# Will this change to a Trainium2 kernel pass its check?

The kernel runs 3 model parts in a row (qformer, siglip, santa) on the 8 cores of one Trainium2 chip. It is written with Tile and Bass and kept as a source tree under src/, which a build step joins into one file. The check builds it, runs it in the instruction-level simulator with the race detector on, and compares the outputs with a reference. The source before the change passes.

## The change

~~~diff
--- a/src/common/norm.py
+++ b/src/common/norm.py
@@ -33,5 +33,6 @@
     kit = s.kit
     if engine == "act":
         return s.op("act", after, kit.act.activation, out, in_, ACT.Identity, bias=stats.nm, scale=stats.rs)
-    return s.op("dve", after, kit.dve.tensor_scalar, out, in_, stats.mv[:, 0:1], stats.rs, ALU.subtract, ALU.mult)
+    call = s.engines[engine].tensor_scalar
+    return s.op(engine, after, call, out, in_, stats.mv[:, 0:1], stats.rs, ALU.subtract, ALU.mult)
 
--- a/src/common/stream.py
+++ b/src/common/stream.py
@@ -35,6 +35,8 @@
     return name, tensor, [(tensor[:, :, :], src.rearrange("(k p) n -> p k n", p=128))]
 def by_blocks(name, tensor, src):
     return name, tensor, [(tensor[:, :, :], src.rearrange("(p k) n -> p k n", p=128))]
+def column(tensor, dst, src):
+    return tensor, dst, src.rearrange("(p k) -> p k", p=128)
 def row(tensor, src, at=0):
     rows, n = tensor.shape[0], src.shape[0]
     src = src.unsqueeze(0)
--- a/src/qformer/config.py
+++ b/src/qformer/config.py
@@ -1,5 +1,6 @@
 DIM = 768
 TILES = DIM // 128
+NEXT = DIM + 384
 HALF = 128
 POSITIONS = 256
 HEAD = 64
--- a/src/qformer/fold.py
+++ b/src/qformer/fold.py
@@ -19,5 +19,8 @@
     first, second = plan.y0[:, CHUNKS[0]], plan.y0[:, CHUNKS[1]]
     stats = plan.stats.view(3, 32)
     root, _ = statistics(s, stats, [first, second, first], eps, [[rows[0]], [rows[1]], []])
-    return normalize(s, "dve", stats, plan.xn0[:, :], plan.y0[:, :], [root])
+    return [
+        normalize(s, "dve", stats, plan.xn0[:, : c.DIM], plan.y0[:, :], [root]),
+        normalize(s, "pool", stats, plan.xn0[:, c.DIM :], first, [root]),
+    ]
 
--- a/src/qformer/layer.py
+++ b/src/qformer/layer.py
@@ -145,8 +145,8 @@
         warm(s, 20, 1)
         done = fold.hand_over(s, plan, after.EPS, rows)
         s.keep(rows, plan.y0)
-        s.keep([done], plan.xn0)
-        s.banks([done], 0, 1, 5, 6)
+        s.keep(done, plan.xn0)
+        s.banks(done, 0, 1, 5, 6)
         s.rest(plan.parts, plan.rows, plan.y0, plan.g_m, plan.b_m, *plan.stats.tensors[:4])
         s.rest(consts.fold, consts.power, consts.zeros)
     stream.batch("w_down b of siglip", gate)
--- a/src/qformer/loads.py
+++ b/src/qformer/loads.py
@@ -1,4 +1,4 @@
-from src.common.stream import by_blocks, by_rows, row
+from src.common.stream import by_blocks, by_rows, column, row
 from src.qformer import config as c
 def early_vectors(kit, plan):
     ins = kit.ins
@@ -32,7 +32,7 @@
     return [(tensor, tensor[:, 0:1], src[0:128].unsqueeze(1)), (tensor, tensor[0:64, 1:2], src[128:192].unsqueeze(1))]
 def columns(ins, tensor, name):
     for i, kind in enumerate("gb"):
-        yield tensor, tensor[:, i, :], ins[f"qformer_{kind}_{name}"].rearrange("(p k) -> p k", p=128)
+        yield column(tensor, tensor[:, i, :], ins[f"qformer_{kind}_{name}"])
 def mix_rows(dst, src):
     grouped = src.rearrange("(g j) n -> j g n", j=c.COLS)
     pairs = src.rearrange("(j h r) n -> h r j n", h=2, r=c.COLS)
--- a/src/qformer/plan.py
+++ b/src/qformer/plan.py
@@ -73,8 +73,8 @@
                 "mixT2": bf(128, c.TILES, c.HALF),
                 "part": bf(128, c.DIM),
                 "parts": bf(128, c.DIM),
-                "xn0": bf(32, c.DIM),
-                "all_xn0": bf(128, 2, c.DIM),
+                "xn0": bf(32, c.NEXT),
+                "all_xn0": bf(128, 2, c.NEXT),
                 "y0": bf(32, c.DIM),
                 "all_y0": bf(128, 2, c.DIM),
             },
--- a/src/santa/attention.py
+++ b/src/santa/attention.py
@@ -3,16 +3,16 @@
 from src.santa import config as c
 LAST = slice(0, c.KEYS - 256)
 NEW = slice(64, 64 + c.BLOCK)
-def past_keys(s, plan, groups, banks, engine):
+def past_keys(s, plan, pairs, banks, engine):
     marks = []
-    for n, number in zip(groups, banks):
-        bank = s.kit.bf16(number)[:, : 3 * c.PAST].rearrange("p (b s) -> p b s", b=3)
-        moves = []
-        for i in range(3):
-            moves += [(bank[:, i, j * 128 : (j + 1) * 128], plan.k[:, 3 * n + i, j, :]) for j in range(2)]
-            moves.append((bank[:, i, 256:320], plan.k[0:64, 3 * n + i, 2, :]))
-        done = flips(s, moves)
-        marks.append(copy(s, engine, plan.kT[:, 3 * n : 3 * n + 3, : c.PAST], bank, [done]))
+    for m, number in zip(pairs, banks):
+        bank = s.kit.bf16(number)[:, : 5 * 128]
+        done = flips(s, [(bank[:, j * 128 : (j + 1) * 128], plan.k[:, m, j, :]) for j in range(5)])
+        for i in range(2):
+            out = plan.kT[:, 2 * m + i, : c.PAST].rearrange("p (n j) -> p j n", j=5)
+            in_ = bank.rearrange("p (j i n) -> p i j n", j=5, i=2)[:, i, :, :]
+            last = copy(s, engine, out, in_, [done])
+        marks.append(last)
     return marks
 def spread(s, plan):
     kit, thin = s.kit, c.THIN
@@ -52,7 +52,7 @@
         done = inverse(s, soft, slice(n, n + 1), [exps[n]], rows)
         shared = share(s, "dve", soft, n, p, [done], rows)
         cols = slice(128 * n, 128 * n + rows.stop)
-        moves = [(turned[:, j, cols], p[:, j * 128 : (j + 1) * 128]) for j in range(2)]
+        moves = [(turned[:, j, cols], p[:, j:256:2]) for j in range(2)]
         flipped = flips(s, [*moves, (turned[LAST, 2, cols], p[:, 256 : c.KEYS])], [shared])
     first = copy(s, "dve", plan.pT[:, 0:2, :], turned[:, 0:2, :], [flipped])
     last = copy(s, "act", plan.pT[LAST, 2, :], turned[LAST, 2, :], [flipped, first])
--- a/src/santa/layer.py
+++ b/src/santa/layer.py
@@ -6,16 +6,18 @@
 def columns(kit, plan, wires, received):
     with section(kit, "santa_project") as s:
         blank = s.op("pool", (), kit.pool.memset, plan.q[:, :, :], 0.0)
-        keys = attention.past_keys(s, plan, (2, 3), (0, 1), "act")
+        s.op("pool", (), kit.pool.tensor_copy, plan.norm[:, :, :], plan.norm16[:, :, :])
+        joined = project.join(s, plan)
+        keys = attention.past_keys(s, plan, (4, 5), (0, 1), "act")
         warm(s, 6, 4)
         project.start(s, plan)
         arrived = project.arrive(s, plan, received)
-        sent = project.project(s, plan, arrived)
+        sent = project.project(s, plan, arrived, joined)
         s.keep([sent], plan.sent)
         s.keep([blank], plan.q)
         s.banks(keys, 0, 1)
         s.banks([sent], 2, 4, 5, 6)
-        s.rest(received, plan.hT, plan.w, plan.b, plan.k, plan.kT, plan.pack.cols)
+        s.rest(received, plan.hT, plan.w, plan.w_kv, plan.b, plan.k, plan.kT, plan.norm, plan.norm16)
         s.rest(kit.consts.eye, kit.consts.ones, kit.consts.zeros)
     wires.post("qkv", [scatter(plan.received[:, :, :], plan.sent[:, :], "R (S b) n -> S b R n")])
 def attend(kit, plan, wires):
--- a/src/santa/loads.py
+++ b/src/santa/loads.py
@@ -1,23 +1,19 @@
-from src.common.stream import by_rows, row
+from src.common.stream import by_rows, column, row
 from src.santa import config as c
 def source(kit, plan):
     ins = kit.ins
-    for name, dst in (("k", plan.k), ("v", plan.v)):
-        past = ins[f"santa_{name}_past"]
-        pairs = past[:, 0, 0:256, :].rearrange("b (p j) e -> p b j e", j=2)
-        rest = past[:, 0, 256:320, :].rearrange("b s e -> s b e")
-        yield f"{name} of santa", dst, [(dst[:, :, 0:2, :], pairs), (dst[0:64, :, 2, :], rest)]
-    parts, at = [], 0
-    for name in ("w_q", "w_k", "w_v"):
-        src = ins["santa_" + name].rearrange("(k p) n -> p k n", p=128)
-        parts.append((plan.w[:, :, at : at + src.shape[2]], src))
-        at += src.shape[2]
-    yield "w_qkv of santa", plan.w, parts
+    k, v = (ins[f"santa_{name}_past"][:, 0, :, :] for name in "kv")
+    yield "k of santa", plan.k, [(plan.k[:, :, :, :], k.rearrange("(m i) (p j) e -> (i p) m j e", i=2, j=5))]
+    pairs, rest = v[:, 0:256, :].rearrange("b (p j) e -> p b j e", j=2), v[:, 256:320, :].rearrange("b s e -> s b e")
+    yield "v of santa", plan.v, [(plan.v[:, :, 0:2, :], pairs), (plan.v[0:64, :, 2, :], rest)]
+    blocks = lambda name: ins["santa_" + name].rearrange("(p k) n -> p k n", p=128)
+    yield "w_kv of santa", plan.w_kv, [(plan.w_kv[:, i, :, :], blocks(name)) for i, name in enumerate(("w_k", "w_v"))]
+    yield "w_q of santa", plan.w, [(plan.w[:, :, 0 : c.COLS], blocks("w_q"))]
     yield by_rows("w_o of santa", plan.w_o, ins["santa_w_o"])
 def late_vectors(kit, plan):
-    ins, pack = kit.ins, plan.pack
-    for name in ("g_a", "b_a"):
-        yield from pack.load_flat(name + " of santa", ins["santa_" + name])
+    ins = kit.ins
+    for i, name in enumerate(("g_a", "b_a")):
+        yield column(plan.norm16, plan.norm16[:, i, :], ins["santa_" + name])
     yield row(plan.b_o, ins["santa_b_o"])
     for name, at in (("b_q", 0), ("b_k", c.COLS), ("b_v", c.COLS + c.THIN)):
         yield row(plan.b, ins["santa_" + name], at=at)
--- a/src/santa/plan.py
+++ b/src/santa/plan.py
@@ -2,12 +2,13 @@
 from src.common.softmax import Soft
 from src.santa import config as c
 class Plan:
-    def __init__(self, kit, vec_at, pack):
+    def __init__(self, kit, vec_at):
         bf = lambda *shape: (list(shape), BF16)
         lay = kit.line_up
         for name, tensor in {
             **lay("a4", {"t_w": bf(128, c.TILES, c.COLS + 2 * c.THIN)}),
-            **lay("a3", {"t_k": bf(128, c.BLOCK, 3, 128), "t_v": bf(128, c.BLOCK, 3, 128)}),
+            **lay("a2", {"w_kv": bf(128, 2, c.TILES, c.THIN)}),
+            **lay("a3", {"t_k": bf(128, 6, 5, 128), "t_v": bf(128, c.BLOCK, 3, 128)}),
             **lay("act", {"t_kT": bf(128, c.BLOCK, c.KEYS), "t_w_o": bf(128, c.TILES, c.COLS)}),
             **lay("kv", {"t_hT": bf(128, c.TILES, c.ROWS), "t_q": bf(128, c.BLOCK, 32), "k_row": bf(c.BLOCK, 128)}),
             **lay("row", {"t_p": bf(128, 2, c.KEYS), "t_pT": bf(128, 3, c.BLOCK * c.HEADS)}),
@@ -20,16 +21,16 @@
                     "t_all_mix": bf(128, 8, c.HEADS * c.BLOCK),
                     "t_y2": bf(c.ROWS, c.COLS),
                 },
-                at=20352,
+                at=21504,
             ),
             **lay("out", {"t_all_y2": bf(c.ROWS, 8, c.COLS)}),
         }.items():
             setattr(self, name.removeprefix("t_"), tensor)
-        self.pack = pack
         rows = {"t_b": bf(1, c.COLS + 2 * c.THIN), "t_b_o": bf(1, c.COLS)}
+        rows |= {"t_norm16": bf(128, 2, c.TILES), "t_norm": ([128, 2, c.TILES], F32)}
         rows |= {"own": bf(2, 32), "far": bf(2, 6, c.BLOCK), "own32": ([2, 32], F32), "far32": ([2, 6, c.BLOCK], F32)}
-        self.b, self.b_o, self.own, self.far, self.own32, self.far32 = lay("vec", rows, vec_at).values()
-        self.soft = Soft(kit, "sa", "vec", vec_at + 1856, 128, 2)
+        self.b, self.b_o, self.norm16, self.norm, self.own, self.far, self.own32, self.far32 = lay("vec", rows, vec_at).values()
+        self.soft = Soft(kit, "sa", "vec", vec_at + 2048, 128, 2)
     def posts(self, before):
         return {
             "y1": [before.all_y1[:, :, :, :]],
--- a/src/santa/project.py
+++ b/src/santa/project.py
@@ -1,25 +1,27 @@
 from src.common.matmul import affine_col, chain, copy, flips
 from src.santa import config as c
-BANKS = (4, 5, 6)
-ORDER = (0, 3, 1, 2, 4, 9, 10, 5, 11, 6, 12, 7, 8, 13, 15, 14)
+PARTS = ((4, "dve", range(0, 5)), (5, "act", range(5, 10)), (6, "dve", range(10, 16)))
+ORDER = (0, 1, 5, 2, 3, 6, 4, 10, 7, 11, 12, 8, 13, 14, 9, 15)
 def start(s, plan):
     out, n = s.kit.f32(2)[: c.ROWS, : c.COLS + 2 * c.THIN], c.ROWS
     s.op("pe", (), s.kit.pe.matmul, out, s.kit.consts.ones[:, :n], plan.b[:, :], start=True, stop=False)
+def join(s, plan):
+    out = plan.w[:, :, c.COLS :].rearrange("p k (i n) -> p i k n", i=2)
+    return s.op("pool", (), s.kit.pool.tensor_copy, out, plan.w_kv[:, :, :, :])
 def arrive(s, plan, received):
-    kit, marks = s.kit, {}
-    spot = lambda t: kit.bf16(BANKS[t // 3])[:, t % 3 * 128 : t % 3 * 128 + c.ROWS]
-    rows = slice(0, c.ROWS)
-    flipped = [
-        flips(s, [(spot(t), received[rows, t * 128 : (t + 1) * 128]) for t in range(3 * n, 3 * n + 3)]) for n in range(3)
-    ]
-    for t in ORDER:
-        once = t % c.ONCE_TILES
-        cols = plan.pack.col("g_a of santa", t), plan.pack.col("b_a of santa", t)
-        engine = ("dve", "act", "dve")[once // 3]
-        marks[t] = affine_col(s, engine, plan.hT[:, t, :], spot(once), *cols, [flipped[once // 3]])
+    kit, marks, rows = s.kit, {}, slice(0, c.ROWS)
+    done = []
+    for bank, engine, tiles in PARTS:
+        spots = {t: kit.bf16(bank)[:, k * c.ROWS : (k + 1) * c.ROWS] for k, t in enumerate(tiles)}
+        done.append((spots, engine, flips(s, [(spot, received[rows, t :: c.TILES]) for t, spot in spots.items()])))
+    for spots, engine, flipped in done:
+        for t, spot in spots.items():
+            cols = plan.norm[:, 0, t : t + 1], plan.norm[:, 1, t : t + 1]
+            marks[t] = affine_col(s, engine, plan.hT[:, t, :], spot, *cols, [flipped])
     return marks
-def project(s, plan, arrived):
+def project(s, plan, arrived, joined):
     out = s.kit.f32(2)[: c.ROWS, : c.COLS + 2 * c.THIN]
-    done = chain(s, out, [(plan.hT[:, t, :], plan.w[:, t, :]) for t in ORDER], start=False, each=[arrived[t] for t in ORDER])
+    pairs = [(plan.hT[:, t, :], plan.w[:, t, :]) for t in ORDER]
+    done = chain(s, out, pairs, [joined], start=False, each=[arrived[t] for t in ORDER])
     return copy(s, "dve", plan.sent[:, :], out, [done])
 
--- a/src/schedule.py
+++ b/src/schedule.py
@@ -26,7 +26,7 @@
         kit.consts = Consts(kit)
         one = QformerPlan(kit)
         two = SiglipPlan(kit, one.end)
-        three = SantaPlan(kit, two.end, two.pack)
+        three = SantaPlan(kit, two.end)
         loads = [*qformer_source(kit, one), *siglip_source(kit, two), *santa_source(kit, three)]
         vectors = [*qformer_vectors(kit, one, two.pack), *siglip_vectors(kit, two), *santa_vectors(kit, three)]
         stream = Stream(kit, between(loads, vectors, "w_co", "w_v of siglip"))
--- a/src/siglip/attention.py
+++ b/src/siglip/attention.py
@@ -4,16 +4,16 @@
 DIMS = slice(0, c.HEAD)
 UNITS = [(h, i) for h in range(c.HEADS) for i in range(2)]
 def arrive(s, plan, received):
-    kit, flipped, marks = s.kit, [], []
-    banks = (0, 5, 6, 7, 3, 4)
-    for t, bank in enumerate(banks):
-        spots = kit.bf16(bank)[:, 0:256]
-        cut = slice(t * 128, (t + 1) * 128)
-        flipped.append(flips(s, [(spots[:, i * 128 : (i + 1) * 128], received[:, i, cut]) for i in range(2)]))
-    for t in range(c.TILES):
-        once, engine = t % c.ONCE_TILES, ("dve", "act")[t % 2]
-        cols = plan.pack.col("g_a", t), plan.pack.col("b_a", t)
-        marks.append(affine_col(s, engine, plan.hT[:, t, :], kit.bf16(banks[once])[:, 0:256], *cols, [flipped[once]]))
+    kit, columns, marks = s.kit, plan.norm_a, []
+    banks = (0, 5, 0, 5, 6, 7, 6, 7, 3)
+    spots = [kit.bf16(bank)[:, t // 2 % 2 * 256 : t // 2 % 2 * 256 + 256] for t, bank in enumerate(banks)]
+    flipped = []
+    for t, spot in enumerate(spots):
+        flipped.append(flips(s, [(spot[:, i * 128 : (i + 1) * 128], received[:, i, t :: c.TILES]) for i in range(2)]))
+    for t, spot in enumerate(spots):
+        last = max(k for k in range(c.TILES) if banks[k] == banks[t])
+        cols = columns[:, 0, t : t + 1], columns[:, 1, t : t + 1]
+        marks.append(affine_col(s, ("dve", "act")[t % 2], plan.hT[:, t, :], spot, *cols, [flipped[last]]))
     return marks
 def project(s, plan, arrived):
     kit, pack = s.kit, plan.pack
@@ -25,7 +25,7 @@
     q_out = [add_col(s, "dve", plan.q[:, h, :], q[:, h * 256 : (h + 1) * 256], pack.col("b_q", h, DIMS), [q_done], c.SCALE) for h in range(2)]
     k_out = []
     for h, engine in enumerate(("act", "dve")):
-        done = chain(s, k[h], pairs(plan.w_k, h), arrived[-2:])
+        done = chain(s, k[h], pairs(plan.w_k, h))
         k_out.append(add_col(s, engine, plan.k[:, h, :], k[h], pack.col("b_k", h, DIMS), [done]))
     rows = lambda i: [(plan.hT[:, t, i * 128 : (i + 1) * 128], plan.w_v[:, t, :]) for t in range(c.TILES)]
     chain(s, v[:, 0 : c.COLS], rows(0))
--- a/src/siglip/config.py
+++ b/src/siglip/config.py
@@ -1,7 +1,6 @@
 DIM = 1152
 TILES = DIM // 128
 ONCE = 768
-ONCE_TILES = ONCE // 128
 HALF = 128
 POSITIONS = 256
 HEAD = 72
@@ -14,12 +13,11 @@
 SCALE = 0.11785113
 EPS = 1e-6
 PACKED = {
-    **dict.fromkeys(("g_a", "b_a", "g_m", "b_m", "b_up of siglip"), 9),
+    **dict.fromkeys(("g_m", "b_m", "b_up of siglip"), 9),
     "b_q": 2,
     "b_k": 2,
     "b_v": 2,
     "b_up": 6,
-    **dict.fromkeys(("g_a of santa", "b_a of santa"), 16),
 }
 def hidden(m):
     return min(128, HIDDEN - m * 128)
--- a/src/siglip/fold.py
+++ b/src/siglip/fold.py
@@ -21,5 +21,8 @@
         seen = s.op("dve", rows, kit.dve.bn_stats, entry, chunk)
     again = s.op("dve", [seen], kit.dve.tensor_copy, st[:, 0:12], st[:, 12:24])
     root = finish_statistics(s, stats, eps, again)
-    return normalize(s, "dve", stats, plan.xn3[:, :], plan.y1[0:16, :], [root])
+    return [
+        normalize(s, "dve", stats, plan.xn3[:, : c.DIM], plan.y1[0:16, :], [root]),
+        normalize(s, "pool", stats, plan.xn3[:, c.DIM :], plan.y1[0:16, :TWICE], [root]),
+    ]
 
--- a/src/siglip/layer.py
+++ b/src/siglip/layer.py
@@ -7,6 +7,7 @@
 from src.siglip import config as c
 def attend(kit, plan, wires, stream, received):
     with section(kit, "siglip_attention") as s:
+        s.op("pool", (), kit.pool.tensor_copy, plan.norm_a[:, :, :], plan.norm_a16[:, :, :])
         warm(s, 14, 0)
         arrived = attention.arrive(s, plan, received)
         gate = s.gate(arrived[0])
@@ -21,7 +22,8 @@
         s.banks([evacuated[1]], 3)
         s.banks([exps[3]], 7, 0)
         s.rest(received, plan.hT, plan.w_q, plan.w_k, plan.w_v, plan.q, plan.k, plan.v, plan.p, plan.pT)
-        s.rest(plan.pack.cols, *plan.soft.tensors, kit.consts.eye, kit.consts.zeros, kit.consts.spill)
+        s.rest(plan.norm_a, plan.norm_a16, plan.pack.cols, *plan.soft.tensors)
+        s.rest(kit.consts.eye, kit.consts.zeros, kit.consts.spill)
     stream.batch("w_o of siglip", gate)
     thin = scatter(plan.all_b[:, :], plan.mix_b[:, :, :], "R i S n -> S (R i) n")
     wires.post("mix3", [scatter(plan.all_a[:, :, :], plan.mix_a[:, :, :], "R p S n -> S p R n"), thin])
@@ -52,21 +54,21 @@
         s.rest(all_y0, plan.x, plan.x1, plan.xn, plan.hmT, plan.hid, plan.all_a, plan.all_b, plan.w_o, plan.w_up, plan.w_down)
         s.rest(plan.b_o, plan.b_down, plan.pack.cols, *plan.stats.tensors)
         s.rest(*kit.consts.close, *kit.consts.quarter, kit.consts.zeros, kit.consts.spill)
-    stream.batch("w_qkv of santa", gate)
+    stream.batch("w_q of santa", gate)
     wires.post("parts3", [scatter(plan.parts[:, :], plan.part[:, :], "R (S r) n -> S (R r) n")])
 def hand_over(kit, plan, wires, next_plan):
     with section(kit, "siglip_fold") as s:
-        keys = keys_ahead.past_keys(s, next_plan, (0, 1), (6, 7), "act")
+        keys = keys_ahead.past_keys(s, next_plan, (0, 1, 2, 3), (6, 7, 1, 5), "act")
         rows = fold.rows(s, plan, (3, 4, 2))
         warm(s, 16, 0)
         done = fold.hand_over(s, plan, after.EPS, rows)
         wide = fold.widen(s, plan, rows)
-        s.keep([done], plan.xn3)
+        s.keep(done, plan.xn3)
         s.keep(rows, plan.y1)
         s.keep([wide], plan.y1_wide)
         s.banks(rows, 3, 4, 2)
-        s.banks([done], 0)
-        s.banks(keys, 6, 7)
+        s.banks(done, 0)
+        s.banks(keys, 6, 7, 1, 5)
         s.rest(plan.parts, plan.y1, next_plan.k, next_plan.kT, *plan.stats.tensors[:4])
         s.rest(kit.consts.fold, kit.consts.eye, kit.consts.power, kit.consts.zeros)
     wires.post("xn3", [gather(plan.all_xn3[:, :], plan.xn3[:, :], "R r n -> S (R r) n")])
--- a/src/siglip/loads.py
+++ b/src/siglip/loads.py
@@ -1,9 +1,9 @@
-from src.common.stream import by_rows, row
+from src.common.stream import by_blocks, by_rows, column, row
 from src.siglip import config as c
 def source(kit, plan):
     ins = kit.ins
     for name in ("w_q", "w_k", "w_v"):
-        yield by_rows(f"{name} of siglip", getattr(plan, name), ins["siglip_" + name])
+        yield by_blocks(f"{name} of siglip", getattr(plan, name), ins["siglip_" + name])
     yield by_rows("w_up of siglip", plan.w_up, ins["siglip_w_up"])
     down, full = ins["siglip_w_down"], (c.HIDDEN_TILES - 1) * 128
     part = lambda a, b: (plan.w_down[:, a:b, :], down[a * 128 : b * 128, :].rearrange("(k p) n -> p k n", p=128))
@@ -18,7 +18,9 @@
     ins, pack = kit.ins, plan.pack
     for name in ("b_q", "b_k"):
         yield pack.load(name, ins["siglip_" + name].rearrange("(h d) -> h d", h=c.HEADS))
-    for name in ("b_v", "g_a", "b_a", "g_m", "b_m"):
+    for i, name in enumerate(("g_a", "b_a")):
+        yield column(plan.norm_a16, plan.norm_a16[:, i, :], ins["siglip_" + name])
+    for name in ("b_v", "g_m", "b_m"):
         yield from pack.load_flat(name, ins["siglip_" + name])
     yield from pack.load_flat("b_up of siglip", ins["siglip_b_up"])
     for name in ("b_o", "b_down"):
--- a/src/siglip/plan.py
+++ b/src/siglip/plan.py
@@ -26,16 +26,18 @@
             **lay("kv", {"s_xn": bf(128, c.DIM), "hmT": bf(128, c.TILES, c.HALF), "s_hid": bf(128, c.HIDDEN_TILES, c.HALF)}),
             **lay("row", {"x": bf(128, c.ONCE), "x1": bf(128, c.DIM)}),
             **lay("wire", {"s_mix_a": bf(128, 8, c.HALF), "s_mix_b": bf(c.THIN, 8, c.HALF), "s_all_a": bf(128, 8, c.HALF),
-                           "s_all_b": bf(128, c.HALF), "s_part": bf(128, c.DIM), "s_parts": bf(128, c.DIM)}, at=20352),
-            **lay("wire", {"xn3": bf(16, c.DIM), "all_xn3": bf(128, c.DIM), "x2_cols": bf(128, 256),
+                           "s_all_b": bf(128, c.HALF), "s_part": bf(128, c.DIM), "s_parts": bf(128, c.DIM)}, at=21504),
+            **lay("wire", {"xn3": bf(16, 2048), "all_xn3": bf(128, 2048), "x2_cols": bf(128, 256),
                            "y1_wide": bf(16, 2048), "y1": bf(32, c.DIM)}),
         }.items():
             setattr(self, name.removeprefix("s_"), tensor)
         self.all_y1 = kit.nc.dram_tensor("all_y1", [2, 8, 16, c.DIM], BF16)
         self.pack = Pack(kit, "pack", vec_at, c.PACKED)
         at = vec_at + Pack.size(sum(c.PACKED.values()))
-        self.b_o, self.b_down = lay("vec", {"s_b_o": bf(1, c.DIM), "s_b_down": bf(1, c.DIM)}, at).values()
-        at += 2 * 2 * c.DIM
+        vectors = {"s_b_o": bf(1, c.DIM), "s_b_down": bf(1, c.DIM)}
+        vectors |= {"s_norm_a16": bf(128, 2, c.TILES), "s_norm_a": ([128, 2, c.TILES], F32)}
+        self.b_o, self.b_down, self.norm_a16, self.norm_a = lay("vec", vectors, at).values()
+        at += 2 * 2 * c.DIM + 64 + 96
         self.soft = Soft(kit, "ss", "vec", at, 128, 4)
         self.stats = Stats(kit, "sn", "vec", at + Soft.size(4), 128, 6)
         self.end = at + Soft.size(4) + Stats.size(6)
~~~

## Review

Nothing has been printed yet beyond the change itself. Which files make up the source tree under src/, so that the placement of memory, the sections and the wires can be found?

~~~text
$ wc -l src/*
    1 src/NAME
  206 src/build.py
   48 src/common/arena.py
   47 src/common/consts.py
   62 src/common/exchange.py
   17 src/common/kit.py
   45 src/common/matmul.py
   20 src/common/mesh.py
   36 src/common/norm.py
   49 src/common/order.py
   23 src/common/softmax.py
   41 src/common/stream.py
   35 src/common/vectors.py
    6 src/main.py
   58 src/qformer/close.py
   15 src/qformer/config.py
   59 src/qformer/cross.py
   22 src/qformer/fold.py
  158 src/qformer/layer.py
   43 src/qformer/loads.py
   27 src/qformer/mlp.py
  108 src/qformer/plan.py
   86 src/qformer/selfattn.py
   34 src/qformer/source.py
   66 src/santa/attention.py
   12 src/santa/close.py
   15 src/santa/config.py
   47 src/santa/layer.py
   23 src/santa/loads.py
   50 src/santa/plan.py
   24 src/santa/project.py
   80 src/schedule.py
   71 src/siglip/attention.py
   40 src/siglip/close.py
   25 src/siglip/config.py
   24 src/siglip/fold.py
   77 src/siglip/layer.py
   25 src/siglip/loads.py
   29 src/siglip/mlp.py
   49 src/siglip/plan.py
 1903 total
~~~

The list shows 40 files, with placement likely in src/common/arena.py and the three plan.py files. What does src/qformer/plan.py place in wire, now that xn0 and all_xn0 widen?

~~~text
$ cat -n src/qformer/plan.py | sed -n '1,80p'
1	from src.common.arena import BF16, F32
2	from src.common.norm import Stats
3	from src.common.softmax import Soft
4	from src.qformer import config as c
5	class Plan:
6	    def __init__(self, kit):
7	        bf = lambda *shape: (list(shape), BF16)
8	        lay = kit.line_up
9	        for name, tensor in lay(
10	            "act",
11	            {
12	                "xs": bf(128, 2, c.DIM),
13	                "x": bf(128, c.DIM),
14	                "xqT": bf(128, c.TILES, c.HALF),
15	                "w_q": bf(128, c.TILES, c.COLS),
16	                "w_k": bf(128, c.TILES, c.COLS),
17	                "w_v": bf(128, c.TILES, c.COLS),
18	                "xsT": bf(128, c.TILES, c.POSITIONS),
19	                "q_a": bf(128, c.HALF),
20	                "q_b": bf(64, c.HALF),
21	                "k_a": bf(128, c.POSITIONS),
22	                "k_b": bf(64, c.POSITIONS),
23	                "v": bf(128, 2, c.COLS),
24	                "p": bf(128, c.HEADS, c.POSITIONS),
25	                "pT": bf(128, c.HEADS * 2, c.HALF),
26	            },
27	        ).items():
28	            setattr(self, name, tensor)
29	        wide = {"cp": bf(128, c.HEADS, c.SOURCE), "cpT": bf(128, c.HEADS * 8, c.HALF)}
30	        self.cp, self.cpT = lay("act", wide, at=3 * c.DIM * 2).values()
31	        self.mem = kit.place("mem", "a0", 0, [128, 4, c.SOURCE_DIM])
32	        self.memT = kit.place("memT", "a1", 0, [128, c.SOURCE_TILES, c.OWN])
33	        self.w_ck, self.w_cv, self.w_o, self.w_co = lay(
34	            "a2",
35	            {
36	                "w_ck": bf(128, c.SOURCE_TILES, c.COLS),
37	                "w_cv": bf(128, c.SOURCE_TILES, c.COLS),
38	                "w_o": bf(128, c.TILES, c.DIM),
39	                "w_co": bf(128, c.TILES, c.DIM),
40	            },
41	        ).values()
42	        self.w_up, self.w_down = lay("a3", {"w_up": bf(128, c.TILES, c.HIDDEN), "w_down": bf(128, c.TILES, c.DIM)}).values()
43	        self.ck_a, self.ck_b, self.cv = lay(
44	            "kv", {"ck_a": bf(128, 2, c.OWN), "ck_b": bf(64, 2, c.OWN), "cv": bf(128, 8, c.COLS)}
45	        ).values()
46	        self.w_cq, self.mixT, self.xn, self.x1T, self.x2T, self.hid, self.cq_a, self.cq_b = lay(
47	            "row",
48	            {
49	                "w_cq": bf(128, c.TILES, c.COLS),
50	                "mixT": bf(128, c.TILES, c.HALF),
51	                "xn": bf(128, c.DIM),
52	                "x1T": bf(128, c.TILES, c.HALF),
53	                "x2T": bf(128, c.TILES, c.HALF),
54	                "hid": bf(128, c.TILES, c.HALF),
55	                "cq_a": bf(128, c.HALF),
56	                "cq_b": bf(64, c.HALF),
57	            },
58	        ).values()
59	        (self.rows,) = lay("act", {"rows0": ([32, c.DIM], F32)}, at=12288).values()
60	        self.wire(kit)
61	        self.vectors(kit)
62	    def wire(self, kit):
63	        bf = lambda *shape: (list(shape), BF16)
64	        placed = kit.line_up(
65	            "wire",
66	            {
67	                "mix1_a": bf(128, c.HALF),
68	                "mix1_b": bf(64, c.HALF),
69	                "all1_a": bf(128, 8, c.HALF),
70	                "all1_b": bf(64, 8, c.HALF),
71	                "mix2_a": bf(128, c.HALF),
72	                "mix2_b": bf(64, c.HALF),
73	                "mixT2": bf(128, c.TILES, c.HALF),
74	                "part": bf(128, c.DIM),
75	                "parts": bf(128, c.DIM),
76	                "xn0": bf(32, c.DIM),
77	                "all_xn0": bf(128, 2, c.DIM),
78	                "y0": bf(32, c.DIM),
79	                "all_y0": bf(128, 2, c.DIM),
80	            },
~~~

In wire, all_y0 now ends at 21248. The change passes lists of marks to keep and banks, and further tensors to rest. How does src/common/order.py track accesses, and what do keep, banks, rest, op and gate do with their marks?

~~~text
$ cat -n src/common/order.py | sed -n '1,49p'
1	from contextlib import contextmanager
2	ENGINES = ("pe", "act", "dve", "pool")
3	RING = 4
4	VECTORS = 3
5	class Lines:
6	    def __init__(self, tc):
7	        names = [*ENGINES, *(f"load{k}" for k in range(RING)), *(f"vec{k}" for k in range(VECTORS))]
8	        self.semaphores = {name: tc.alloc_semaphore(name) for name in names}
9	        self.gate, self.opened = tc.alloc_semaphore("gate"), 0
10	def whole(tensor):
11	    return tensor[tuple(slice(None) for _ in tensor.shape)]
12	class Section:
13	    def __init__(self, kit, lines, done):
14	        self.kit, self.lines, self.done = kit, lines, done
15	        self.count, self.reached = {}, {}
16	        self.engines = {"pe": kit.pe, "act": kit.act, "dve": kit.dve, "pool": kit.pool, "sp": kit.sp}
17	    def mark(self, line, ins, by=1):
18	        ins.then_inc(self.lines[line], by)
19	        self.count[line] = self.count.get(line, 0) + by
20	        return line, self.count[line]
21	    def wait(self, engine, *marks):
22	        for mark in marks:
23	            line, n = mark
24	            if self.reached.get((engine, line), 0) < n:
25	                self.engines[engine].wait_ge(self.lines[line], n)
26	                self.reached[engine, line] = n
27	    def op(self, engine, after, call, *args, **kwargs):
28	        self.wait(engine, *after)
29	        return self.mark(engine, call(*args, **kwargs))
30	    def gate(self, *marks):
31	        self.wait("pool", *marks)
32	        lines = self.kit.lines
33	        self.kit.pool.nop().then_inc(lines.gate, 1)
34	        lines.opened += 1
35	        return lines.opened
36	    def keep(self, marks, *tensors):
37	        for line, n in marks:
38	            self.done.setdefault((self.lines[line], n), []).extend(whole(t) for t in tensors)
39	    def rest(self, *tensors):
40	        self.keep([*self.count.items()], *tensors)
41	    def banks(self, marks, *numbers):
42	        self.keep(marks, *(self.kit.arena.banks[k] for k in numbers))
43	@contextmanager
44	def section(kit, name):
45	    done = {}
46	    with kit.tc.tile_critical(name=name, done=done):
47	        s = Section(kit, kit.lines.semaphores, done)
48	        yield s
49	        s.rest()
~~~

In src/common/order.py, wait_ge is called in Section.wait alone. The change drops a wait on the k chains. What do the chains in src/siglip/attention.py wait for, and which banks do they write while affine_col may still read transposes?

~~~text
$ cat -n src/siglip/attention.py | sed -n '1,71p'
1	from src.common.matmul import add_col, affine_col, chain, copy, flips
2	from src.common.softmax import expo, inverse, peak, share
3	from src.siglip import config as c
4	DIMS = slice(0, c.HEAD)
5	UNITS = [(h, i) for h in range(c.HEADS) for i in range(2)]
6	def arrive(s, plan, received):
7	    kit, flipped, marks = s.kit, [], []
8	    banks = (0, 5, 6, 7, 3, 4)
9	    for t, bank in enumerate(banks):
10	        spots = kit.bf16(bank)[:, 0:256]
11	        cut = slice(t * 128, (t + 1) * 128)
12	        flipped.append(flips(s, [(spots[:, i * 128 : (i + 1) * 128], received[:, i, cut]) for i in range(2)]))
13	    for t in range(c.TILES):
14	        once, engine = t % c.ONCE_TILES, ("dve", "act")[t % 2]
15	        cols = plan.pack.col("g_a", t), plan.pack.col("b_a", t)
16	        marks.append(affine_col(s, engine, plan.hT[:, t, :], kit.bf16(banks[once])[:, 0:256], *cols, [flipped[once]]))
17	    return marks
18	def project(s, plan, arrived):
19	    kit, pack = s.kit, plan.pack
20	    head = lambda h: slice(h * c.HEAD, (h + 1) * c.HEAD)
21	    pairs = lambda w, h: [(w[:, t, head(h)], plan.hT[:, t, :]) for t in range(c.TILES)]
22	    q, k, v = kit.f32(1)[DIMS, :], [kit.f32(b)[DIMS, 0:256] for b in (2, 4)], kit.f32(3)
23	    for h in range(c.HEADS):
24	        q_done = chain(s, q[:, h * 256 : (h + 1) * 256], pairs(plan.w_q, h), each=None if h else arrived)
25	    q_out = [add_col(s, "dve", plan.q[:, h, :], q[:, h * 256 : (h + 1) * 256], pack.col("b_q", h, DIMS), [q_done], c.SCALE) for h in range(2)]
26	    k_out = []
27	    for h, engine in enumerate(("act", "dve")):
28	        done = chain(s, k[h], pairs(plan.w_k, h), arrived[-2:])
29	        k_out.append(add_col(s, engine, plan.k[:, h, :], k[h], pack.col("b_k", h, DIMS), [done]))
30	    rows = lambda i: [(plan.hT[:, t, i * 128 : (i + 1) * 128], plan.w_v[:, t, :]) for t in range(c.TILES)]
31	    chain(s, v[:, 0 : c.COLS], rows(0))
32	    scored = score(s, plan, q_out[1], k_out)
33	    v_done = chain(s, v[:, c.COLS : 2 * c.COLS], rows(1))
34	    return q_out, k_out, v_done, scored
35	def score(s, plan, q_out, k_out):
36	    units = []
37	    for (h, i), bank in zip(UNITS, (5, 6, 7, 0)):
38	        out, q = s.kit.f32(bank)[:, 0:256], plan.q[:, h, i * 128 : (i + 1) * 128]
39	        units.append((out, s.op("pe", [q_out, k_out[h]], s.kit.pe.matmul, out, q, plan.k[:, h, :], start=True, stop=True)))
40	    return units
41	def attend(s, plan, scored, v_done):
42	    kit, soft, p = s.kit, plan.soft, plan.p
43	    pad = s.op("pool", (), kit.pool.memset, plan.v[:, :, c.HEAD : 2 * c.HEAD], 0.0)
44	    tops = [peak(s, soft, slice(n, n + 1), out, [mark]) for n, (out, mark) in enumerate(scored)]
45	    exps = [expo(s, soft, n, p[:, n, :], out, [tops[n]]) for n, (out, _) in enumerate(scored)]
46	    heads = plan.v[:, :, :].rearrange("p i (g d) -> p i g d", g=3)[:, :, 0::2, :]
47	    v_out = copy(s, "act", heads, kit.f32(3)[:, : 2 * c.COLS].rearrange("p (i h d) -> p i h d", i=2, h=2), [v_done])
48	    turned = []
49	    for n, (h, i) in enumerate(UNITS):
50	        done = inverse(s, soft, slice(n, n + 1), [exps[n]])
51	        shared = share(s, "dve", soft, n, p[:, n, :], [done])
52	        tiles = kit.bf16((1, 2, 5, 6)[n])[:, 0:256].rearrange("p (k n) -> p k n", k=2)
53	        flipped = flips(s, [(tiles[:, kt, :], p[:, n, kt * 128 : (kt + 1) * 128]) for kt in range(2)], [shared])
54	        turned.append(copy(s, "act" if n % 2 else "dve", plan.pT[:, h, :, i * 128 : (i + 1) * 128], tiles, [flipped]))
55	    wide, thin = kit.f32(4)[:, 0:256], kit.f32(3)[: c.THIN, 0:256]
56	    s.wait("pe", pad, v_out)
57	    pairs = lambda h, cols: [(plan.v[:, kt, cols], plan.pT[:, h, kt, :]) for kt in range(2)]
58	    chain(s, wide, pairs(0, slice(0, 128)), turned[0:2], stop=False)
59	    chain(s, wide, pairs(1, slice(c.HEAD, c.HEAD + 128)), turned[2:4], start=False)
60	    mixed = chain(s, thin, pairs(1, slice(c.HEAD + 128, 3 * c.HEAD)))
61	    return turned, exps, mixed
62	def send_copies(s, plan, mixed):
63	    kit, pack, rows = s.kit, plan.pack, slice(0, c.THIN)
64	    pair = lambda t, n: t[:n, 0:2, :].rearrange("p i n -> p (i n)")
65	    a = add_col(s, "dve", pair(plan.mix_a, 128), kit.f32(4)[:, 0:256], pack.col("b_v", 0), [mixed])
66	    b = add_col(s, "act", pair(plan.mix_b, c.THIN), kit.f32(3)[rows, 0:256], pack.col("b_v", 1, rows), [mixed])
67	    marks = []
68	    for tensor, first, n in ((plan.mix_a, a, 128), (plan.mix_b, b, c.THIN)):
69	        rest = tensor[:, 2:8, :].rearrange("p (c i) n -> p c (i n)", i=2)
70	        marks.append(copy(s, "dve", rest, pair(tensor, n).unsqueeze(1).to_broadcast([n, 3, 256]), [first]))
71	    return (a, b), marks
~~~

The change passes new arguments to copy, flips, chain and affine_col. What do these helpers in src/common/matmul.py wait for and return?

~~~text
$ cat -n src/common/matmul.py | sed -n '1,45p'
1	from concourse import mybir
2	ALU = mybir.AluOpType
3	ACT = mybir.ActivationFunctionType
4	def chain(s, out, pairs, after=(), start=True, stop=True, each=None):
5	    s.wait("pe", *after)
6	    last = len(pairs) - 1
7	    for i, (lhs_t, rhs) in enumerate(pairs):
8	        if each:
9	            s.wait("pe", each[i])
10	        ins = s.kit.pe.matmul(out, lhs_t, rhs, start=start and i == 0, stop=stop and i == last)
11	    return s.mark("pe", ins)
12	def flips(s, moves, after=()):
13	    s.wait("pe", *after)
14	    eye = s.kit.consts.eye
15	    for out, in_ in moves:
16	        rows = in_.shape[0]
17	        ins = s.kit.pe.transpose(out, in_, eye[:rows, :rows])
18	    return s.mark("pe", ins)
19	def spread(s, out, row, n, start=True):
20	    return s.op("pe", (), s.kit.pe.matmul, out, row, s.kit.consts.ones[:, :n], start=start, stop=False)
21	def add_col(s, engine, out, in_, col, after=(), scale=None):
22	    if engine == "act":
23	        return s.op("act", after, s.kit.act.activation, out, in_, ACT.Identity, bias=col)
24	    call = s.engines[engine].tensor_scalar
25	    if scale is None:
26	        return s.op(engine, after, call, out, in_, col, None, ALU.add)
27	    return s.op(engine, after, call, out, in_, col, scale, ALU.add, ALU.mult)
28	def preload(s, func):
29	    spill = s.kit.consts.spill[:, :]
30	    return s.op("act", (), s.kit.act.activation, spill, s.kit.consts.zeros[:, 0:1], func)
31	def warm(s, n, bank):
32	    kit = s.kit
33	    for _ in range(n):
34	        ins = kit.pe.matmul(kit.f32(bank), kit.consts.zeros[:, :128], kit.consts.zeros[:, :], start=True, stop=True)
35	    return s.mark("pe", ins)
36	def affine_col(s, engine, out, in_, gain, bias, after=()):
37	    if engine == "act":
38	        return s.op("act", after, s.kit.act.activation, out, in_, ACT.Identity, bias=bias, scale=gain)
39	    return s.op(engine, after, s.engines[engine].tensor_scalar, out, in_, gain, bias, ALU.mult, ALU.add)
40	def copy(s, engine, out, in_, after=(), scale=None):
41	    if scale is not None and engine != "act":
42	        return s.op(engine, after, s.engines[engine].tensor_scalar, out, in_, scale, None, ALU.mult)
43	    if engine == "act":
44	        return s.op("act", after, s.kit.act.activation, out, in_, ACT.Copy, scale=1.0 if scale is None else scale)
45	    return s.op(engine, after, s.engines[engine].tensor_copy, out, in_)
~~~

The answer is that the copies into norm_a and norm discard their pool marks, while arrive gives affine_col flipped as its sole mark; other open hazards: PSUM banks 0 and 5-7 reuse, dropped k wait, wire overlap. Where does existing code copy, list and read norm_a?

~~~text
$ grep -rnE 'norm_a|norm_c|norm16|columns\(' src
src/schedule.py:52:        santa.columns(kit, three, wires, two.all_xn3)
src/qformer/selfattn.py:31:    k_a_done = columns(k_a, plan.w_k, A, plan.xsT, each=[turned[0]] * 3 + [turned[1]] * 3)
src/qformer/selfattn.py:32:    k_b_done = columns(k_b, plan.w_k, B, plan.xsT)
src/qformer/selfattn.py:34:    columns(q[LOW, 128:256], plan.w_q, B, plan.xqT, after=[xq], stop=False)
src/qformer/selfattn.py:35:    q_done = columns(q[:, 0:128], plan.w_q, A, plan.xqT)
src/qformer/layer.py:44:        s.op("pool", (), kit.pool.tensor_copy, plan.norm_a[:, :, :], plan.norm_a16[:, :, :])
src/qformer/layer.py:51:        s.rest(plan.memT, plan.w_ck, plan.b_ck, plan.norm_a, plan.norm_a16)
src/qformer/layer.py:65:        normed = close.norm(s, plan, FIRST, (0, 3), projected, plan.x1T, plan.norm_a, fill)
src/qformer/layer.py:75:        s.rest(plan.norm_a, *plan.stats.tensors, kit.consts.eye, kit.consts.power)
src/qformer/layer.py:82:        s.op("pool", (), kit.pool.tensor_copy, plan.norm_c[:, :, :], plan.norm_c16[:, :, :])
src/qformer/layer.py:106:        s.rest(plan.b_cq, plan.b_cv, plan.norm_c, plan.norm_c16, *plan.soft.tensors, kit.consts.eye, kit.consts.zeros, kit.consts.spill)
src/qformer/layer.py:119:        normed = close.norm(s, plan, rows, (2, 3), projected, plan.x2T, plan.norm_c, lambda: warm(s, 14, 5))
src/qformer/layer.py:134:        s.rest(plan.b_co, plan.b_down, pack.cols, plan.norm_c, *plan.stats.tensors, *consts.close, *consts.quarter)
src/qformer/plan.py:99:        items |= dict.fromkeys(("norm_a16", "norm_c16"), ([128, 2, c.TILES], BF16))
src/qformer/plan.py:100:        items |= dict.fromkeys(("norm_a", "norm_c"), ([128, 2, c.TILES], F32))
src/qformer/loads.py:6:    cols = [part for name in ("b_v", "b_ck") for part in head_columns(getattr(plan, name), ins["qformer_" + name])]
src/qformer/loads.py:7:    return rows("b_q", "b_k"), [*cols, *rows("b_o"), *columns(ins, plan.norm_a16, "a")]
src/qformer/loads.py:24:        yield from head_columns(getattr(plan, name), kit.ins["qformer_" + name])
src/qformer/loads.py:30:    yield from columns(ins, plan.norm_c16, "c")
src/qformer/loads.py:31:def head_columns(tensor, src):
src/qformer/loads.py:33:def columns(ins, tensor, name):
src/santa/layer.py:6:def columns(kit, plan, wires, received):
~~~

The answer is that qformer copies norm_a at line 44 of src/qformer/layer.py, lists it by rest at line 51 and reads it around line 65. Order inside a section rests on explicit waits as far as src/common/order.py shows. Does the library's tile_critical add waits between the instructions of one block?

~~~text
$ grep -rnE tile_critical lib/concourse
(library or docs, not printed)
~~~

Section waits are not yet shown to be complemented by automatic ones. What do the docs say on critical blocks and on the ordering inside them?

~~~text
$ grep -rnE 'tile_critical|critical' docs
(library or docs, not printed)
~~~

The docs grep pointed to 02-tile.md lines 118 to 155 for critical sections. Do they state that Tile adds no waits inside a body, and what does done change?

~~~text
$ cat -n docs/trainium-docs/programming-models/02-tile.md | sed -n '114,158p'
(library or docs, not printed)
~~~

By lines 118 and 153 of the Tile page, Tile puts no waits between one instruction of a body and another; in a section with done=, as src/common/order.py opens them, it makes a body instruction wait for what came earlier on the tensors that this instruction accesses. The change removes packed vectors and reads norm_a and norm instead. How did src/common/vectors.py order the conversion of a packed column?

~~~text
$ cat -n src/common/vectors.py | sed -n '1,35p'
1	from src.common.arena import F32
2	from src.common.matmul import copy, flips
3	class Pack:
4	    def __init__(self, kit, name, at, rows):
5	        self.kit, self.row, n = kit, {}, 0
6	        for vector, count in rows.items():
7	            self.row[vector] = n
8	            n += count
9	        self.n = n
10	        self.rows = kit.place(f"{name}_rows", "vec", at, [n, 128])
11	        self.cols = kit.place(f"{name}_cols", "vec", at + 256, [128, n], F32)
12	    @staticmethod
13	    def size(rows):
14	        return 256 + (4 * rows + 31) // 32 * 32
15	    def load(self, vector, src, row=0, at=0):
16	        r = self.row[vector] + row
17	        rows, width = src.shape
18	        return self.rows, self.rows[r : r + rows, at : at + width], src
19	    def load_flat(self, vector, src):
20	        full = src.shape[0] // 128
21	        yield self.load(vector, src[: full * 128].rearrange("(a b) -> a b", b=128))
22	        if src.shape[0] % 128:
23	            yield self.load(vector, src[full * 128 :].unsqueeze(0), row=full)
24	    def clear(self, s):
25	        s.keep([s.op("pool", (), self.kit.pool.memset, self.rows[:, :], 0.0)], self.rows)
26	    def turn(self, s, bank):
27	        turned = self.kit.bf16(bank)[:, : self.n]
28	        flipped = flips(s, [(turned, self.rows[:, :])])
29	        done = copy(s, "dve", self.cols[:, :], turned, [flipped])
30	        s.keep([flipped], self.rows)
31	        s.keep([done], self.cols)
32	        s.banks([done], bank)
33	    def col(self, vector, k=0, parts=slice(0, 128)):
34	        c = self.row[vector] + k
35	        return self.cols[parts, c : c + 1]
~~~

The change widens xn0 and xn3 before they are posted. How does src/common/exchange.py send a post and wait for it?

~~~text
$ cat -n src/common/exchange.py | sed -n '1,62p'
1	from concourse import mybir
2	from concourse.libnrt import PhysicalAddress, get_dma_mask_from_physical, logical_to_physical_core_id
3	from src.common.mesh import CORES
4	GROUP = [list(range(CORES))]
5	NODE = 128
6	class Exchange:
7	    def __init__(self, kit, posts):
8	        self.kit, self.posts = kit, posts
9	        shared = [ap for aps in posts.values() for ap in aps]
10	        self.context = kit.tc.collective(replica_groups=GROUP, shared_outs=shared, sems=len(posts))
11	        self.cc = self.context.__enter__()
12	        self.slots = dict(zip(posts, self.cc.sems, strict=True))
13	    def post(self, name, sends):
14	        total = 0
15	        for kind, dst, src, pattern, sizes in sends:
16	            form = {kind: pattern, "sizes": sizes}
17	            total += self.cc.remote_dma_broadcast_einops(dst, src, remote_sem=self.slots[name], **form)
18	        self.cc.wait_inc(self.slots[name], total, acquire=list(self.posts[name]))
19	    def swap(self, name, sends):
20	        for arm in self.kit.tc.SwitchCoreId([mybir.EngineType.Pool], n=NODE):
21	            route = self.route(arm.logical, arm.logical ^ 1)
22	            for dst, src in sends:
23	                self.cc.remote_dma(dst, src, remote_sem=self.slots[name], **route)
24	            total = len(sends) * engines(route)
25	        self.cc.wait_inc(self.slots[name], total, acquire=list(self.posts[name]))
26	    def to_half(self, name, sends):
27	        slot, sent = self.slots[name], self.slots[name + " sent"]
28	        for arm in self.kit.tc.SwitchCoreId([mybir.EngineType.Pool], n=NODE):
29	            rank = arm.logical % CORES
30	            done = total = 0
31	            for other in sorted(range(rank % 2, CORES, 2), key=lambda o: o // 4 == rank // 4):
32	                route = self.route(arm.logical, arm.logical - rank + other)
33	                for dst, src in sends(rank // 2):
34	                    self.cc.remote_dma(dst, src, remote_sem=slot, local_sem=sent, **route)
35	                    done += engines(route)
36	                total += len(sends(other // 2)) * engines(self.route(arm.logical - rank + other, arm.logical))
37	            sources = [src for _, src in sends(rank // 2)]
38	            self.cc.wait_inc(sent, done, acquire_for_writing=sources, block_collective=True)
39	            self.cc.wait_inc(slot, total, acquire=list(self.posts[name]))
40	    def to_first(self, name, sends):
41	        slot = self.slots[name]
42	        for arm in self.kit.tc.SwitchCoreId([mybir.EngineType.Pool], n=NODE):
43	            rank = arm.logical % CORES
44	            for dst, src in sends(rank):
45	                self.cc.remote_dma(dst, src, remote_sem=slot, **self.route(arm.logical, arm.logical - rank))
46	            if rank == 0:
47	                total = sum(len(sends(r)) * engines(self.route(r, 0)) for r in range(CORES))
48	                self.cc.wait_inc(slot, total, acquire=list(self.posts[name]))
49	    @staticmethod
50	    def route(here, there):
51	        source, target = logical_to_physical_core_id(here), logical_to_physical_core_id(there)
52	        address = PhysicalAddress.from_phys(target)
53	        mask = get_dma_mask_from_physical(source, target)
54	        return {"pid": address.pnc, "routing_id": address.rid, "dma_engine_mask": mask}
55	    def close(self):
56	        self.context.__exit__(None, None, None)
57	def engines(route):
58	    return bin(route["dma_engine_mask"]).count("1")
59	def gather(dst, src, pattern, **sizes):
60	    return "repeat", dst, src, pattern, sizes
61	def scatter(dst, src, pattern, **sizes):
62	    return "rearrange", dst, src, pattern, sizes
~~~

Which engine holds a collective's wait_inc, since that may bear on how late the Pool copy into norm_a runs against the read?

~~~text
$ grep -rnE 'wait_inc.{0,160}(GpSimd|Pool|gpsimd|engine)|(GpSimd|Pool|gpsimd).{0,120}wait_inc|block_collective' lib/concourse/tile.py
(library or docs, not printed)
~~~

The answer is that a wait_inc on one of a collective's own semaphores (not a kept one), without block_collective=True, executes nothing itself (Exchange.post in src/common/exchange.py uses that default), so Pool likely copies early, yet no wait orders the copy before the read. What does the check report for the changed kernel?

## Verdict

1. The change replaces packed gain and bias columns by norm_a and norm, which Pool copies from norm_a16 and norm16 inside siglip_attention and santa_project.
2. Before, Pack.turn wrote pack.cols and kept its mark (vectors.py 29-31). The qformer copy at layer.py 44 is listed by rest at 51, ahead of its reader at 65.
3. Now both copies discard their marks. Both arrive functions give affine_col only PE transpose marks, and Section.op waits for just those (order.py 27-29). PE's warm and flips wait for no mark of the Pool copy. The joined mark reaches only PE, after affine_col. Tile adds no waits between the instructions of a body. DVE and ACT therefore read norm_a and norm unordered with Pool's write: this should fire.
4. PSUM: affine_col waits for the last flip in its bank; the first q chain waits for all arrived marks, so the dropped k wait is covered.
5. Memory: all_y0 ends at 21248, below 21504. y1 at 12800-15104 lies over all_xn0. With done=, Tile takes two tensors as aliases if alloc_sbuf_tensor_at put them on common bytes under different names (02-tile.md 154; a handle built by hand is none), and it orders accesses to them, save among the instructions of one body.
6. Permutations: p*9+t and p*16+t match the column loads and by_blocks.
7. Open: the detector's method and Pool's simulated timing were not read; a late copy would be a bad read. An early copy is likely, giving a data race.

Forecast: data race.

## The check

~~~text
tile_stack_qformer_siglip_santa.py: 38 modules, 1751 lines
E   concourse.bass_interp.WorkerRaceCondition: Worker process crashed during simulation: 1 (exit code 1), 2 (exit code 1), 3 (exit code 1), 5 (exit code 1), 6 (exit code 1), 7 (exit code 1), 8 (exit code 1)
E   Worker 1 raised bass_rust.RaceCondition: Single-core race (core 0)
E   READ(timed_kernel/s_norm_a_211) without proper synchronization with prior op WRITE(timed_kernel/s_norm_a_211) which is Pool instruction #27, but this READ is only synchronized with Pool instructions through #26.
E   Prior Instruction I-2850 :  PL TensorCopy out=[dt.float32@timed_kernel/s_norm_a_211_set:[[18, 128], [1, 18]]] in=[dt.bfloat16@timed_kernel/s_norm_a16_210_set:[[18, 128], [1, 18]]]  update:S[pool]++1 layer=timed_kernel
E   Current Instruction I-2884 : DVE TensorScalarPtr wait:S[DMAHOSTGEN2_88]>=32 out=[dt.bfloat16@timed_kernel/hT_184_set:[[2304, 128], [1, 256]]] in=[dt.bfloat16@bank0_set:[[1024, 128], [1, 256]], dt.float32@timed_kernel/s_norm_a_211_set:[[18, 128], [1, 1]], dt.float32@timed_kernel/s_norm_a_211_set+9:[[18, 128], [1, 1]]] op0=AluOpType.mult reverse0=False op1=AluOpType.add reverse1=False apply_transpose=False is_tensor_scalar_addr=False is_scalar_tensor_tensor=False is_tensor_tensor_scan=False negate_second_output=False  update:S[dve]++1 layer=timed_kernel
E   Prior WRITE AP: PhysicalAccessPattern(ap=[[18, 128], [1, 18]], offset=0, dtype=dt.float32, dynamic_ap_info=None, memref='timed_kernel/s_norm_a_211', memsetref='timed_kernel/s_norm_a_211_set', shape_register=None, bass_ap=None)
E   Current READ AP: PhysicalAccessPattern(ap=[[18, 128], [1, 1]], offset=0, dtype=dt.float32, dynamic_ap_info=None, memref='timed_kernel/s_norm_a_211', memsetref='timed_kernel/s_norm_a_211_set', shape_register=None, bass_ap=None)
E   Shadow view of prior WRITE:830
E   Shadow view of current READ:847
E   Prior Instruction Traceback:
E     File "test_sim_stack_qformer_siglip_santa.py", line 1161, in test_tile_stack_qformer_siglip_santa
E       _rtest()
E     File "test_sim_stack_qformer_siglip_santa.py", line 867, in test_tile_stack_qformer_siglip_santa
E       _ret = tile_stack_qformer_siglip_santa_kernel(tc, ins, outs)
E     File "src/main.py:6, in tile_stack_qformer_siglip_santa_kernel
E       schedule__run(tc, ins, outs)
E     File "src/schedule.py:45, in schedule__run
E       siglip_layer__attend(kit, two, wires, stream, one.all_xn0)
E     File "src/siglip/layer.py:10, in siglip_layer__attend
E       s.op("pool", (), kit.pool.tensor_copy, plan.norm_a[:, :, :], plan.norm_a16[:, :, :])
E     File "src/common/order.py:29, in op
E       return self.mark(engine, call(*args, **kwargs))
E   Current Instruction Traceback:
E     File "test_sim_stack_qformer_siglip_santa.py", line 1161, in test_tile_stack_qformer_siglip_santa
E       _rtest()
E     File "test_sim_stack_qformer_siglip_santa.py", line 867, in test_tile_stack_qformer_siglip_santa
E       _ret = tile_stack_qformer_siglip_santa_kernel(tc, ins, outs)
E     File "src/main.py:6, in tile_stack_qformer_siglip_santa_kernel
E       schedule__run(tc, ins, outs)
E     File "src/schedule.py:45, in schedule__run
E       siglip_layer__attend(kit, two, wires, stream, one.all_xn0)
E     File "src/siglip/layer.py:12, in siglip_layer__attend
E       arrived = siglip_attention__arrive(s, plan, received)
E     File "src/siglip/attention.py:16, in siglip_attention__arrive
E       marks.append(common_matmul__affine_col(s, ("dve", "act")[t % 2], plan.hT[:, t, :], spot, *cols, [flipped[last]]))
E     File "src/common/matmul.py:39, in common_matmul__affine_col
E       return s.op(engine, after, s.engines[engine].tensor_scalar, out, in_, gain, bias, common_matmul__ALU.mult, common_matmul__ALU.add)
E     File "src/common/order.py:29, in op
E       return self.mark(engine, call(*args, **kwargs))
E   caused by RuntimeError: in instruction I-2884: OpDebugInfo(OpDebugInfoData { op_name: None, tensorizer_id: None, filename: Some("tile_stack_qformer_siglip_santa.py"), lineno: Some(213), bass_funcname: Some("common_order__Section.op"), kernel_name: Some("test_tile_stack_qformer_siglip_santa:timed_kernel"), 
E   (The other workers' errors are in this exception's `raised`, and on stderr.)
1 failed
~~~

## Finding the cause

The result shows the RaceCondition: DVE reads norm_a at src/siglip/attention.py 16 without a wait for Pool instruction 27. The copy of norm in src/santa/layer.py discards its mark likewise. Does passing both copy marks to affine_col remove the race, and does the check then pass?

The message names a WRITE of s_norm_a by Pool instruction 27, a TensorCopy issued at src/siglip/layer.py 10, and a DVE TensorScalarPtr read of it at src/siglip/attention.py 16. The reader is synchronized with Pool through instruction 26 alone, one short of the copy. The changed line 10 discards the mark of s.op, and arrive gives affine_col the PE transpose mark flipped[last] as its sole mark, while PE has no wait for the copy there. Tile adds no waits between the instructions of a tile_critical body. The change also copies norm16 into norm in the santa_project section and discards that mark, and affine_col in src/santa/project.py waits for flipped alone, so DVE and ACT have the same gap there.

~~~diff
--- a/src/santa/layer.py
+++ b/src/santa/layer.py
@@ -6,12 +6,12 @@
 def columns(kit, plan, wires, received):
     with section(kit, "santa_project") as s:
         blank = s.op("pool", (), kit.pool.memset, plan.q[:, :, :], 0.0)
-        s.op("pool", (), kit.pool.tensor_copy, plan.norm[:, :, :], plan.norm16[:, :, :])
+        widened = s.op("pool", (), kit.pool.tensor_copy, plan.norm[:, :, :], plan.norm16[:, :, :])
         joined = project.join(s, plan)
         keys = attention.past_keys(s, plan, (4, 5), (0, 1), "act")
         warm(s, 6, 4)
         project.start(s, plan)
-        arrived = project.arrive(s, plan, received)
+        arrived = project.arrive(s, plan, received, widened)
         sent = project.project(s, plan, arrived, joined)
         s.keep([sent], plan.sent)
         s.keep([blank], plan.q)
--- a/src/santa/project.py
+++ b/src/santa/project.py
@@ -8,7 +8,7 @@
 def join(s, plan):
     out = plan.w[:, :, c.COLS :].rearrange("p k (i n) -> p i k n", i=2)
     return s.op("pool", (), s.kit.pool.tensor_copy, out, plan.w_kv[:, :, :, :])
-def arrive(s, plan, received):
+def arrive(s, plan, received, widened):
     kit, marks, rows = s.kit, {}, slice(0, c.ROWS)
     done = []
     for bank, engine, tiles in PARTS:
@@ -17,7 +17,7 @@
     for spots, engine, flipped in done:
         for t, spot in spots.items():
             cols = plan.norm[:, 0, t : t + 1], plan.norm[:, 1, t : t + 1]
-            marks[t] = affine_col(s, engine, plan.hT[:, t, :], spot, *cols, [flipped])
+            marks[t] = affine_col(s, engine, plan.hT[:, t, :], spot, *cols, [widened, flipped])
     return marks
 def project(s, plan, arrived, joined):
     out = s.kit.f32(2)[: c.ROWS, : c.COLS + 2 * c.THIN]
--- a/src/siglip/attention.py
+++ b/src/siglip/attention.py
@@ -3,7 +3,7 @@
 from src.siglip import config as c
 DIMS = slice(0, c.HEAD)
 UNITS = [(h, i) for h in range(c.HEADS) for i in range(2)]
-def arrive(s, plan, received):
+def arrive(s, plan, received, widened):
     kit, columns, marks = s.kit, plan.norm_a, []
     banks = (0, 5, 0, 5, 6, 7, 6, 7, 3)
     spots = [kit.bf16(bank)[:, t // 2 % 2 * 256 : t // 2 % 2 * 256 + 256] for t, bank in enumerate(banks)]
@@ -13,7 +13,7 @@
     for t, spot in enumerate(spots):
         last = max(k for k in range(c.TILES) if banks[k] == banks[t])
         cols = columns[:, 0, t : t + 1], columns[:, 1, t : t + 1]
-        marks.append(affine_col(s, ("dve", "act")[t % 2], plan.hT[:, t, :], spot, *cols, [flipped[last]]))
+        marks.append(affine_col(s, ("dve", "act")[t % 2], plan.hT[:, t, :], spot, *cols, [widened, flipped[last]]))
     return marks
 def project(s, plan, arrived):
     kit, pack = s.kit, plan.pack
--- a/src/siglip/layer.py
+++ b/src/siglip/layer.py
@@ -7,9 +7,9 @@
 from src.siglip import config as c
 def attend(kit, plan, wires, stream, received):
     with section(kit, "siglip_attention") as s:
-        s.op("pool", (), kit.pool.tensor_copy, plan.norm_a[:, :, :], plan.norm_a16[:, :, :])
+        widened = s.op("pool", (), kit.pool.tensor_copy, plan.norm_a[:, :, :], plan.norm_a16[:, :, :])
         warm(s, 14, 0)
-        arrived = attention.arrive(s, plan, received)
+        arrived = attention.arrive(s, plan, received, widened)
         gate = s.gate(arrived[0])
         q_out, k_out, v_done, scored = attention.project(s, plan, arrived)
         turned, exps, mixed = attention.attend(s, plan, scored, v_done)
~~~

The check likely passes. DVE and ACT wait for the Pool copy before their first read of norm_a and of norm, so both races should be gone. Pool's copies stand early in their sections and wait for no mark of these readers, so a deadlock is unlikely; outputs likely match the reference.

~~~text
tile_stack_qformer_siglip_santa.py: 38 modules, 1751 lines
Relative error of output 0 in the simulator: 4.840e-03
Relative error of output 1 in the simulator: 5.900e-03
Relative error of output 2 in the simulator: 6.648e-03
1 passed
~~~

The fix was run again with one part left out at a time (lines of the changed kernel):
- src/santa/layer.py:9: needed; without it: E   NameError: name 'widened' is not defined
- src/santa/layer.py:14: needed; without it: E   TypeError: santa_project__arrive() missing 1 required positional argument: 'widened'
- src/santa/project.py:11: needed; without it: E   TypeError: santa_project__arrive() takes 3 positional arguments but 4 were given
- src/santa/project.py:20: needed; without it: E   concourse.bass_interp.WorkerRaceCondition: Worker process crashed during simulation: 1 (exit code 1), 2 (exit code 1), 3 (exit code 1), 4 (exit code 1), 5 (exit code 1), 6 (exit code 1), 7 (exit c
- src/siglip/attention.py:6: needed; without it: E   TypeError: siglip_attention__arrive() takes 3 positional arguments but 4 were given
- src/siglip/attention.py:16: needed; without it: E   concourse.bass_interp.WorkerRaceCondition: Worker process crashed during simulation: 2 (exit code 1), 5 (exit code 1), 6 (exit code 1), 7 (exit code 1), 8 (exit code 1)
- src/siglip/layer.py:10: needed; without it: E   NameError: name 'widened' is not defined
- src/siglip/layer.py:12: needed; without it: E   TypeError: siglip_attention__arrive() missing 1 required positional argument: 'widened'

## Why

In src/siglip/layer.py line 10, Pool copies norm_a16 into norm_a, and the change discards that copy's mark. In the same section, src/siglip/attention.py line 16 gave affine_col a PE transpose mark alone. According to 02-tile.md, Tile puts no waits between one instruction of a tile_critical body and another. The RaceCondition named a DVE read of norm_a synchronized with Pool through instruction 26, while the copy is instruction 27. The section santa_project had the same gap for norm. With both marks passed to affine_col the check passed; leaving out the mark at attention.py line 16 or at src/santa/project.py line 20 brought a WorkerRaceCondition, whose printed part names no tensor.

In these runs, leaving the Pool copy's mark out of the waits of affine_col in the copy's own section brought a race, and waiting for that mark held.

Read before the verdict: src/qformer/plan.py:1-80, src/common/order.py:1-49, src/siglip/attention.py:1-71, src/common/matmul.py:1-45, docs/trainium-docs/programming-models/02-tile.md:114-158, src/common/vectors.py:1-35, src/common/exchange.py:1-62.
